# Will this change to a Trainium2 kernel pass its check?

The kernel runs 3 model parts in a row (falcon, hunyuan, whisper) on the 8 cores of one Trainium2 chip. It is written with Tile and Bass and kept as a source tree under src/, which a build step joins into one file. The check builds it, runs it in the instruction-level simulator with the race detector on, and compares the outputs with a reference. The source before the change passes.

## The change

~~~diff
--- a/src/hunyuan/ffn.py
+++ b/src/hunyuan/ffn.py
@@ -96,7 +96,7 @@
             if tt == 0:
                 k.outg[tt].share(k.exchange, o[:], "sent")
             else:
-                k.outg[tt].to_rank0(k.exchange, o[:], own=True, group="down")
+                k.outg[tt].to_rank0(k.exchange, o[:], own=True, group="rows")
     def settle(self):
         self.k.exchange.settle("down")
     def store(self, *tts):
--- a/src/schedule.py
+++ b/src/schedule.py
@@ -23,7 +23,7 @@
     down = Down(h)
     hunyuan.ffn_up(h, down, turn, load_next=lambda: load_whisper(w), load_between=lambda ap: load_k(w, ap))
     tiles = [*hunyuan.down_tiles(h), *whisper.receive_tiles(w)]
-    program.exchange.open(Block(tiles, 11 + 20))
+    program.exchange.open(Block(tiles, 11 + 21))
     whisper.take_rows(w, h.outg[0])
     whisper.start(w)
     whisper.to_x1(w, down)
--- a/src/whisper/loads.py
+++ b/src/whisper/loads.py
@@ -54,11 +54,11 @@
     co += [Load(k.w_coC, [(k.w_coC[64:128], wco[128:192])])]
     return [co, *([load] for load in k.w_cv.loads())]
 def up_weights(k):
+    k.w_up = weight(k, "w_up", UP, 2, frame="up")
+    return [k.w_up.loads()[0:2], k.w_up.loads()[2:3]]
+def last_weights(k):
     landed(k)
-    k.w_up = weight(k, "w_up", UP, 2, frame="up")
-    loads = k.w_up.loads()
-    return [loads[n : n + 2] for n in range(0, len(loads), 2)]
-def down_weights(k):
     k.w_down = weight(k, "w_down", D, 1, NM, frame="down")
-    return [[load] for load in k.w_down.loads()]
+    down = k.w_down.loads()
+    return [k.w_up.loads()[3:], down[0:2], down[2:3], down[3:4], down[4:5]]
 
--- a/src/whisper/plan.py
+++ b/src/whisper/plan.py
@@ -8,7 +8,7 @@
     co_projection, cross_mix, cross_norm, cross_out, cross_q, cross_q_tiles, cross_qc_tile, cross_scores,
     cross_exp, cross_max, cross_spread, cross_transpose, fold_cq, gather_cmix, spread_cq, swap_cq,
 )
-from src.whisper.loads import down_weights, late_weights, load_rest, up_weights
+from src.whisper.loads import last_weights, late_weights, load_rest, up_weights
 from src.whisper.mlp import exchange_partials, final_residual, gather_output, mlp, reduce_columns, up_bias
 from src.whisper.project import o_projection, residual, residual_columns
 from src.whisper.self_attn import (
@@ -94,32 +94,32 @@
     self_mix_transpose(k, (2,))
     self_mix(k, (2,))
     gather_mixC(k)
+    k.bg.loads += up_weights(k)
     k.res1 = residual(k, k.xb, 4, 0, "res1")
-    run("K10 K11 K20 K21")
+    half, total, rows = down.steps(2)
+    run("K10")
+    half()
+    run("K11 K20")
+    total()
+    run("K21")
+    rows()
     run("M0 norms")
     o_projection(k, lambda: run("T30 T31"), lambda: run("T40 K30"), lambda: run("K31"))
 def to_cross_mix(k, down):
     bg, run = k.bg, k.bg.run
+    down.settle()
     down.send(4)
-    bg.loads += up_weights(k)
-    steps = down.steps(2)
+    bg.loads += last_weights(k)
     run("T41")
     fold_cq(k)
     run("M2 K40")
     swap_k(k, 0, 4)
     run("K41")
     spread_cq(k)
-    steps.pop(0)()
-    run("T50 T51")
-    steps.pop(0)()
-    run("v_bias K50 K51")
-    steps.pop(0)()
-    down.deliver(2)
-    run("M4")
+    run("T50 T51 v_bias K50 K51 M4")
     bg.settle()
     swap_k(k, 4, 6)
-    down.settle()
-    bg.loads += down_weights(k)
+    down.deliver(2)
     cross_q(k, lambda: run("V00"))
     run("V01 V10")
     swap_cq(k)
~~~

## Review

The diff queues the first three w_up chunks before the residual, puts the last two with w_down into last_weights, and moves down.settle and down.deliver. The first question is how weight, landed and the frames named in src/whisper/loads.py place these tiles, and what landed waits for.

~~~text
$ cat -n src/whisper/loads.py | sed -n '1,66p'
1	from src.common.base import BF, NC
2	from src.common.ordering import hold
3	from src.common.stream import Load
4	from src.common.vectors import rows_load, side_by_side
5	from src.common.weights import Weight, rows_along
6	from src.whisper.config import CW, D, NF, NK, NM, UP
7	from src.whisper.frames import AHEAD, load_frames
8	def weight(k, name, cols, per=None, n=NK, **how):
9	    return Weight(k, name, rows_along(k.ins[name][:, :], n), n, cols, per, **how)
10	def load_first(k):
11	    ins, early = k.ins, "early"
12	    k.w_qkv = [weight(k, "w_" + n, CW, frame=early) for n in "qkv"]
13	    k.w_ck = weight(k, "w_ck", 320, 5, frame=early)
14	    k.mem = {f: k.ahead(f"mem{f}", [128, D], BF) for f in range(AHEAD, NF)}
15	    k.w_cv = weight(k, "w_cv", 320, 5, frame=early)
16	    k.w_oO = k.ahead("w_oO", [128, NC, CW], BF)
17	    k.w_oC = k.ahead("w_oC", [128, 2, CW], BF)
18	    k.w_cq = weight(k, "w_cq", CW, frame=early)
19	    wo = ins["w_o"][:, :].rearrange("(i r) c -> r i c", r=320)
20	    mid = ins["w_o"][:, :].rearrange("(i r) c -> i r c", r=320)[:, 128:192].rearrange("i (s q) c -> i s (q c)", q=2)
21	    w_o = [Load(k.w_oO, [(k.w_oO[:, 0::2], wo[0:128]), (k.w_oO[:, 1::2], wo[192:320])])]
22	    w_o += [Load(k.w_oC, [(k.w_oC[:].rearrange("p q c -> p (q c)"), mid)])]
23	    w_qkv = [w.load(0) for w in k.w_qkv]
24	    k.rest = [w_o, [*load_frames(k, range(AHEAD, NF)), *k.w_cq.loads()]]
25	    k.first += [load.tile[:] for load in [*w_qkv, *k.w_ck.loads(), *w_o, *k.rest[1], *k.w_cv.loads()]]
26	    k.stream.section("whisper", [vectors(k), w_qkv])
27	def load_k(k, ap):
28	    k.stream.after_arrival("w_ck", k.w_ck.loads(), ap)
29	def load_rest(k):
30	    k.stream.section("whisper_rest", k.rest)
31	def vectors(k):
32	    rows = [
33	        ("rowsA", D, ("g_a", "b_a")), ("rowsB", D, ("g_c", "b_c", "g_m", "b_m")),
34	        ("rowsO", CW, ("b_o", "b_co", "b_down")), ("b_ck", 320, ("b_ck",)), ("b_cv", 320, ("b_cv",)),
35	        ("b_cq", CW, ("b_cq",)), ("b_up", UP, ("b_up",)),
36	    ]
37	    loads = []
38	    for name, width, inputs in rows:
39	        tile = k.ahead(name, [len(inputs), width], BF)
40	        setattr(k, name, tile)
41	        loads.append(rows_load(k, tile, inputs))
42	    k.b_qkv = k.ahead("b_qkv", [1, 3 * CW], BF)
43	    return loads + [side_by_side(k, k.b_qkv, ("b_q", "b_k", "b_v"), CW)]
44	def landed(k):
45	    for ap in k.first:
46	        hold(k.nc.sync, ap)
47	    k.first = []
48	def late_weights(k):
49	    k.w_coO = k.at("w_coO", [128, NC, CW], BF)
50	    k.w_coC = k.at("w_coC", [128, 4, CW], BF)
51	    k.nc.gpsimd.memset(k.w_coC[0:64], 0.0)
52	    wco = k.ins["w_co"][:, :].rearrange("(i r) c -> r i c", r=320)
53	    co = [Load(k.w_coO, [(k.w_coO[:, 0::2], wco[0:128])]), Load(k.w_coO, [(k.w_coO[:, 1::2], wco[192:320])])]
54	    co += [Load(k.w_coC, [(k.w_coC[64:128], wco[128:192])])]
55	    return [co, *([load] for load in k.w_cv.loads())]
56	def up_weights(k):
57	    landed(k)
58	    k.w_up = weight(k, "w_up", UP, 2, frame="up")
59	    loads = k.w_up.loads()
60	    return [loads[n : n + 2] for n in range(0, len(loads), 2)]
61	def down_weights(k):
62	    k.w_down = weight(k, "w_down", D, 1, NM, frame="down")
63	    return [[load] for load in k.w_down.loads()]
~~~

landed holds the sync engine on each tile in k.first; the change moves it from before w_up to before w_down, and weight passes the frame on to Weight. Which lines of src define or pass on frames such as "up", "down" and "early"?

~~~text
$ grep -rnE 'frame|def ahead|def at\(|landed|"w_up|w_down|w_oO|w_oC|\bregion' src
src/hunyuan/config.py:19:        "w_up": cols, "b_up": vec, "w_down": rows,
src/hunyuan/plan.py:69:    k.wup = Weight(k, "w_up", rows_apart(k.ins["w_up"]), KT, HID, 3)
src/hunyuan/plan.py:102:    k.wdn = Weight(k, "w_down", rows_apart(k.ins["w_down"]), HT, D, 2)
src/hunyuan/plan.py:103:    k.stream.after_arrival("w_down", k.wdn.loads(), k.rall[:])
src/whisper/config.py:15:    for n in ("w_q", "w_k", "w_v", "w_o", "w_cq", "w_co", "w_up"):
src/whisper/config.py:23:    spec["w_down"] = (EVERY, None)
src/whisper/mlp.py:80:        row, hid = k.w_down.row(m), k.hid[:, m, :]
src/whisper/mlp.py:88:    k.drain.run("down", [k.hid, k.w_down.chunks[-1][0]], last)
src/whisper/project.py:31:    tiles = [(k.w_oO[:, r, :], k.MO[:, r, :]) for r in range(NC)]
src/whisper/project.py:32:    tiles += [(k.w_oC[:, q, :], k.MC[:, q, :]) for q in range(2)]
src/whisper/frames.py:8:def load_frames(k, fs):
src/whisper/frames.py:14:    k.stream.section("mem", [load_frames(k, range(AHEAD))])
src/whisper/frames.py:15:def turn_frames(k, f, half, ps):
src/whisper/frames.py:23:        copy(k.nc, ACT, turn_frames(k, f, half, ps), ps[:])
src/whisper/frames.py:24:def alloc_frames(k):
src/whisper/loads.py:7:from src.whisper.frames import AHEAD, load_frames
src/whisper/loads.py:12:    k.w_qkv = [weight(k, "w_" + n, CW, frame=early) for n in "qkv"]
src/whisper/loads.py:13:    k.w_ck = weight(k, "w_ck", 320, 5, frame=early)
src/whisper/loads.py:15:    k.w_cv = weight(k, "w_cv", 320, 5, frame=early)
src/whisper/loads.py:16:    k.w_oO = k.ahead("w_oO", [128, NC, CW], BF)
src/whisper/loads.py:17:    k.w_oC = k.ahead("w_oC", [128, 2, CW], BF)
src/whisper/loads.py:18:    k.w_cq = weight(k, "w_cq", CW, frame=early)
src/whisper/loads.py:21:    w_o = [Load(k.w_oO, [(k.w_oO[:, 0::2], wo[0:128]), (k.w_oO[:, 1::2], wo[192:320])])]
src/whisper/loads.py:22:    w_o += [Load(k.w_oC, [(k.w_oC[:].rearrange("p q c -> p (q c)"), mid)])]
src/whisper/loads.py:24:    k.rest = [w_o, [*load_frames(k, range(AHEAD, NF)), *k.w_cq.loads()]]
src/whisper/loads.py:44:def landed(k):
src/whisper/loads.py:57:    landed(k)
src/whisper/loads.py:58:    k.w_up = weight(k, "w_up", UP, 2, frame="up")
src/whisper/loads.py:62:    k.w_down = weight(k, "w_down", D, 1, NM, frame="down")
src/whisper/loads.py:63:    return [[load] for load in k.w_down.loads()]
src/whisper/background.py:6:from src.whisper.frames import AHEAD, alloc_frames, turn_frames
src/whisper/background.py:13:    alloc_frames(k)
src/whisper/background.py:21:            dst = turn_frames(k, f, half, pt)
src/whisper/context.py:10:        frames = dict(early=WHISPER_EARLY, up=WHISPER_UP, down=WHISPER_DOWN)
src/whisper/context.py:11:        memory = Memory(program.arena, WHISPER, WHISPER_KEPT, WHISPER_BANKS, **frames)
src/whisper/context.py:15:    def ahead(self, name, shape, dtype):
src/schedule.py:11:from src.whisper.frames import AHEAD, load_ahead, turn_ahead
src/schedule.py:16:    def ahead(*args):
src/common/arena.py:45:    def __init__(self, arena, places, kept, banks, **frames):
src/common/arena.py:48:        self.frames = {name: Frame(arena, spans) for name, spans in frames.items()}
(81 lines in all)
~~~

src/whisper/context.py:10 maps the frames to WHISPER_EARLY, WHISPER_UP and WHISPER_DOWN, and src/common/arena.py:45-48 builds a Frame from each. How does the arena hand out a place, and what does it do when two tiles claim the same bytes?

~~~text
$ cat -n src/common/arena.py | sed -n '1,75p'
1	from src.common.base import bytes_of
2	from src.common.layout import END
3	BANK = 2048
4	class Arena:
5	    def __init__(self, tc, stack):
6	        self.sbuf = stack.enter_context(tc.sbuf_pool(name="arena", bufs=1))
7	        self.psum = stack.enter_context(tc.psum_pool(name="banks", bufs=1))
8	        self.serial = 0
9	    def _name(self, name):
10	        self.serial += 1
11	        return f"{name}_{self.serial}"
12	    def tile(self, name, shape, dtype, offset):
13	        assert offset + bytes_of(shape, dtype) <= END, (name, shape, offset)
14	        return self.sbuf.tile(list(shape), dtype, name=self._name(name), offset=offset)
15	    def bank(self, name, shape, dtype, bank):
16	        return self.psum.tile(list(shape), dtype, name=self._name(name), offset=BANK * bank)
17	class Frame:
18	    def __init__(self, arena, spans):
19	        self.arena, self.spans = arena, [list(span) for span in spans]
20	    def take(self, size):
21	        for span in self.spans:
22	            if span[0] + size <= span[1]:
23	                span[0] += size
24	                return span[0] - size
25	        raise MemoryError(f"{size} bytes, left: {self.spans}")
26	    def tile(self, name, shape, dtype):
27	        return self.arena.tile(name, shape, dtype, self.take(bytes_of(shape, dtype)))
28	class Ring:
29	    def __init__(self, arena, name, shape, dtype, offset=0, n=1, banks=None):
30	        self.arena, self.name, self.shape, self.dtype = arena, name, shape, dtype
31	        self.offset, self.banks, self.turn = offset, banks, 0
32	        self.n = n if banks is None else len(banks)
33	    def next(self):
34	        k, self.turn = self.turn % self.n, self.turn + 1
35	        if self.banks is not None:
36	            return self.arena.bank(self.name, self.shape, self.dtype, self.banks[k])
37	        return self.arena.tile(self.name, self.shape, self.dtype, self.offset + k * bytes_of(self.shape, self.dtype))
38	class Turns:
39	    def __init__(self, tiles):
40	        self.tiles, self.turn = tiles, 0
41	    def next(self):
42	        self.turn += 1
43	        return self.tiles[(self.turn - 1) % len(self.tiles)]
44	class Memory:
45	    def __init__(self, arena, places, kept, banks, **frames):
46	        self.arena, self.places, self.banks = arena, places, banks
47	        self.kept = Frame(arena, kept)
48	        self.frames = {name: Frame(arena, spans) for name, spans in frames.items()}
49	        self.taken = dict.fromkeys(banks, 0)
50	    def at(self, key, shape, dtype, name=None, plus=0):
51	        return self.arena.tile(name or key, shape, dtype, self.places[key] + plus)
52	    def keep(self, name, shape, dtype, frame=None):
53	        return self.frame(frame).tile(name, shape, dtype)
54	    def frame(self, name):
55	        return self.kept if name is None else self.frames[name]
56	    def ring(self, key, shape, dtype, n=1, frame=None):
57	        if key in self.banks:
58	            return Ring(self.arena, key, shape, dtype, banks=self.banks[key])
59	        if key in self.places:
60	            return Ring(self.arena, key, shape, dtype, self.places[key], n)
61	        return Ring(self.arena, key, shape, dtype, self.frame(frame).take(n * bytes_of(shape, dtype)), n)
62	    def bank(self, key, shape, dtype, at=None, name=None):
63	        if at is None:
64	            banks = self.banks[key]
65	            at = banks[self.taken[key] % len(banks)]
66	            self.taken[key] += 1
67	        return self.arena.bank(name or key, shape, dtype, at)
~~~

In which order do the steps around the moved calls in src/whisper/plan.py run?

~~~text
$ cat -n src/whisper/plan.py | sed -n '24,100p'
24	    k.MO = k.keep("MO", [128, NC, T], BF)
25	    k.MC = k.keep("MC", [128, 2, T], BF)
26	    k.X1 = k.keep("X1", [128, NK, T], BF)
27	    k.kx = k.keep("kx", [128, HF], BF)
28	    k.kco = k.keep("kco", [128, HF], BF)
29	    k.kcr = k.keep("kcr", [128, HF], BF)
30	    k.vr = k.keep("vr", [128, NF, 192], BF)
31	    k.vo = k.keep("vo", [128, NF, 128], BF)
32	    k.CO = k.keep("CO", [128, NC, T + TC], BF)
33	    k.X2 = k.keep("X2", [128, NK // 2, 256], BF)
34	    k.ST1 = k.keep("ST1", [128, T], BF)
35	    k.ST2 = k.keep("ST2", [128, T], BF)
36	    k.Y3 = k.keep("Y3", [128, NK * T], BF)
37	    k.OUT = Rows(k.keep("OUT", [T, NC, CW], BF))
38	    shared = [
39	        k.qkc_in, k.cqc, k.MO, k.MC, k.X1, k.kx, k.kcr, k.vr, k.vo, k.CO, k.X2, k.ST1, k.ST2, k.Y3, k.OUT,
40	    ]
41	    k.received = [t[:] for t in shared if t is not k.OUT]
42	    return shared
43	def start(k):
44	    k.nc.scalar.preload_act_table_set("natural_log_exp_and_others")
45	    core_registers(k)
46	    constants(k)
47	def to_x1(k, down):
48	    k.bg = background(k)
49	    k.bg.units.update(down.units)
50	    down.ran = lambda last: setattr(k, "last", last)
51	    run, warm = k.bg.run, lambda n, bank=4: keep_warm(k, n, bank)
52	    down.tile(1)
53	    k.lnA, out = feature_columns(k, k.rowsA, "lnA", "lnA", F32)
54	    out()
55	    qkv_bias(k)
56	    hold(k.nc.sync, k.x)
57	    load_rest(k)
58	    more_constants(k)
59	    ln1_normalize(k)
60	    run("D20 D21 D22")
61	    ln1_transpose(k)
62	    out = residual_columns(k)
63	    project_qkv(k, 0)
64	    project_qkv(k, 1)
65	    out()
66	    evacuate_qk(k)
67	    k.bg.settle()
68	    swap_c(k)
69	    down.send(2)
70	    project_qkv(k, 2)
71	    k.bg.loads += late_weights(k)
72	    self_transposes(k)
73	    run("D30")
74	    self_scores(k, 0)
75	    self_scores(k, 1)
76	    evacuate_v(k)
77	    run("D31 D32")
78	    self_softmax(k, 0)
79	    self_softmax(k, 1)
80	    k.bg.settle()
81	    down.send(3)
82	    self_mix_transpose(k, (0, 1))
83	    self_mix(k, (0, 1))
84	    gather_mixO(k)
85	    row_tables(k)
86	    late_constants(k)
87	    down.finish(1)
88	    run("D40 D41")
89	    self_transposes_c(k)
90	    run("D42")
91	    self_scores(k, 2)
92	    run("k_bias own K00 K01")
93	    self_softmax(k, 2)
94	    self_mix_transpose(k, (2,))
95	    self_mix(k, (2,))
96	    gather_mixC(k)
97	    k.res1 = residual(k, k.xb, 4, 0, "res1")
98	    run("K10 K11 K20 K21")
99	    run("M0 norms")
100	    o_projection(k, lambda: run("T30 T31"), lambda: run("T40 K30"), lambda: run("K31"))
~~~

Frame.take adds sizes inside fixed spans, and Ring and tile place bytes without testing for live neighbours (arena.py:12-37); the diff shows that the old up_weights came after o_projection. arena.py:2 imports from src.common.layout. Who else lies in WHISPER_UP, and does that include a tile the earlier w_up load could cover?

~~~text
$ cat -n src/common/layout.py | sed -n '1,80p'
1	KB = 1024
2	END = 207 * KB + 512
3	SHARED = (209920, END)
4	FALCON = dict(
5	    w_up0=0, w_up1=16 * KB,
6	    x_late=0,
7	    h_in=16 * KB,
8	    w_o=32 * KB,
9	    mix_in=48 * KB,
10	    outbuf=32 * KB,
11	    own=76 * KB,
12	    h2=64 * KB,
13	    x2=80 * KB,
14	    mix_src=88 * KB,
15	    x=92 * KB, xn=100 * KB, h=108 * KB, w_qkv=124 * KB, v=148 * KB, ka=153 * KB, qa=161 * KB, pt=169 * KB,
16	    mix=181 * KB, junk=182 * KB,
17	    w_up2=92 * KB, w_up3=108 * KB, w_down1=124 * KB, w_down2=140 * KB, recv=156 * KB, part=168 * KB,
18	    rest=181 * KB,
19	)
20	FALCON_KEPT = [(189 * KB, SHARED[0])]
21	FALCON_BANKS = dict(acc=(0, 1), s0=(2,), s1=(3,), st=(4,), pv=(6, 7))
22	R4 = 0
23	R0 = R4 + 24640
24	R5 = R0 + 32768
25	E1 = R5 + 13824
26	R2 = E1 + 21440
27	R1 = R2 + 34144
28	R3 = R1 + 30976
29	E2 = R3 + 16896
30	E3 = E2 + 23904
31	HUNYUAN = dict(
32	    wmodA=156 * KB, wmodB=167 * KB, cond=180 * KB, silt=180 * KB + 352, sil=180 * KB + 384, part66=180 * KB + 416,
33	    mods=R2, bm01r=R2 + 11264, wqkv=R2 + 16896, bqkvr=R2 + 28512, hrows=R2 + 29920,
34	    bqkv=R2 - 1056, sq=R2 - 1568, ss=R2 - 1184, hT=R2, zn=R2 + 30048, z=R3 + 5632,
35	    w_o=R1, w_cq=R0, w_co=R2, qT=R4, kT=R4 + 3072, V=R4 + 6144, pt=R4 + 8288, mix=R4 + 22112,
36	    memx=R3, wckv=R5 + 8192,
37	    p=R4, cpt=R4 + 4096, mix2=R4 + 7168, mix2T=R4 + 9984, q2=R4 + 12096, x2b=R4 + 13632, csq=R4 + 15744,
38	    qc=R5, cT=R5 + 3072, x2rows=R5 + 5184, rall=R5 + 8000, x2tok=R5 + 11072, cAll=R3,
39	    w_up=R1, part=R1 + 16896, w_down=R0, hid=R0 + 22528,
40	    t4=R4, o=R4 + 5632, xb=R4 + 7168, u3=R4 + 17856, recv0=R1 + 25344, outg0=R1 + 28160, recv=R2, outg=R2 + 16896,
41	)
42	EARLY = [(E1, R2 - 1568), (E2, E3)]
43	HUNYUAN_KEPT = [(E3, SHARED[0])]
44	HUNYUAN_BANKS = dict(
45	    condT=(5,), modps=(6, 7), b01ps=(5,), bqkvps=(6,), turnh=(4,),
46	    tp=(4, 5, 6, 7),
47	    e=(0, 2),
48	    xot=(4, 5), mxt=(3, 7), acc=(0, 1, 2, 4, 5, 6),
49	    cacc=(0, 1), cs=(3, 4, 7, 3, 0, 1, 4, 7), css=(2,), ctp=(5,), cpv=(6,), m2t=(2,), coacc=(0, 1, 7),
50	    mean=(3,), var=(4,), gps=(6,), bps=(5,), xps=(6, 7),
51	    up=(0, 1, 2, 3, 4, 5), dn=(6, 7, 6, 0, 1, 2) + (0, 1) * 4 + (0, 1, 3, 5),
52	)
53	WHISPER = dict(
54	    mem0=R1 + 16896, mem1=R1 + 19456, mem2=R1 + 22016,
55	    memT=R1, w_coO=R0 + 22528, w_coC=R0 + 25088,
56	    P0=E1 + 17280, P1=E2,
57	)
58	WHISPER_EARLY = [(E1, R2), (E2, E3), (R4 + 9280, R4 + 17856)]
59	WHISPER_UP = [(E1 + 7680, E1 + 17280), (E2 + 17280, E2 + 19840), (E2 + 3200, E2 + 5760)]
60	WHISPER_DOWN = [(R2, R2 + 7680), (E2 + 5760, E2 + 10880)]
61	WHISPER_BESIDE = [(R3, E2), (R1 + 7680, R1 + 16896), (R5, R5 + 11072), (R4 + 17856, R0), (R0 + 31744, R5),
62	                  (R0 + 16896, R0 + 22528), (R2 + 16896, R2 + 19712)]
63	WHISPER_BEHIND = [(R1 + 16896, R1 + 25344)]
64	WHISPER_TAIL = [(R1, R1 + 7680)]
65	WHISPER_KEPT = WHISPER_BESIDE + WHISPER_BEHIND + WHISPER_TAIL
66	WHISPER_BANKS = dict(
67	    lnA=(5,), hT=(7, 5), b_qkv=(2,), xres=(3,), qk=(6,), v=(7,),
68	    qkT=(5,), qkcT=(7,), s=(6, 5, 7), sPT=(6,), smix=(5,),
69	    ahead=(2, 0, 1), memT=(0, 1), kv=(2, 3, 4), kv_late=(6, 7),
70	    x=(5, 6), gram=(7,),
71	    cqrows=(0,), cqgb=(5,), cq=(7,), cqT=(7,), cqcT=(5,),
72	    cs=(0, 3), PT=(0, 1, 3, 4), norm=(0,), co=(2,), coc=(5,),
73	    upgb=(4,), x2t=(7,), up=(0, 1, 2, 3, 4), dn=(7, 5, 0), ln3=(6,), red=(4,),
74	)
75	def _apart(what, spans):
76	    spans = sorted(spans)
77	    for (_, end), (start, _) in zip(spans, spans[1:]):
78	        assert end <= start, (what, end, start)
79	def _of(places, **sizes):
80	    return [(places[key], places[key] + size) for key, size in sizes.items()]
~~~

layout.py:58-59 shows WHISPER_UP, (E1+7680, E1+17280), (E2+17280, E2+19840) and (E2+3200, E2+5760), lying inside the spans of WHISPER_EARLY. Hazards so far: early tiles read after w_up is placed, and a lost wait of the sync engine. What do the K and V units in background read?

~~~text
$ cat -n src/whisper/background.py | sed -n '1,80p'
1	from src.common.base import ALU, BF, F32, block
2	from src.common.evacuate import ACT, DVE, copy, shift
3	from src.common.ordering import scoped
4	from src.common.planner import Background
5	from src.whisper.config import HF, NF, NK
6	from src.whisper.frames import AHEAD, alloc_frames, turn_frames
7	from src.whisper.vectors import vector_units
8	def background(k):
9	    clash = lambda pending, name: pending[:1] == "T" and name[0] not in "TD" and pending[1] == name[1]
10	    return Background(k.stream, kv_units(k), clash, lambda: k.last)
11	def kv_units(k):
12	    nc = k.nc
13	    alloc_frames(k)
14	    k.kn = k.keep("kn", [128, 2 * HF], BF)
15	    k.vn = k.keep("vn", [128, NF, 320], BF)
16	    k.b_ckf = k.keep("b_ckf", [128, 3])
17	    k.kv = "kv"
18	    def transpose(f, half):
19	        def unit():
20	            pt = k.bank("memT", [128, 5, 128], BF)
21	            dst = turn_frames(k, f, half, pt)
22	            return lambda: copy(nc, (DVE, ACT)[half], dst, pt[:])
23	        return unit
24	    def k_heads(f, n):
25	        cell = {}
26	        dst, bias = k.kn[:, block(NF * n + f)], k.b_ckf[:, n : n + 1]
27	        cols = slice(192 * n, 192 * n + 128)
28	        def multiply(half):
29	            of_mem = lambda a: k.memT[f][:, a, :]
30	            k.last = k.w_ck.stationary(nc, cell["ps"][:], of_mem, cols, range(5 * half, 5 * half + 5))
31	        def first():
32	            cell["ps"] = k.bank(k.kv, [128, 128], F32)
33	            multiply(0)
34	        def second():
35	            multiply(1)
36	            ps = cell["ps"]
37	            return lambda: shift(nc, (DVE, ACT)[n], dst, ps[:], bias)
38	        def whole():
39	            first()
40	            return second()
41	        return first, second, whole
42	    def k_middle(f):
43	        def unit():
44	            ps = k.bank(k.kv, [128, 128], F32)
45	            for a in range(NK):
46	                for b in range(2):
47	                    nc.tensor.matmul(
48	                        ps[64 * b : 64 * b + 64, :], lhsT=k.w_ck.row(a)[:, 128:192], rhs=k.memT[f + b][:, a, :],
49	                        start=a == 0, stop=a == NK - 1,
50	                    )
51	            def out():
52	                for b in range(2):
53	                    half = slice(64 * b, 64 * b + 64)
54	                    shift(nc, ACT, k.kco[0:64, block(f + b)], ps[half, :], k.b_ckf[half, 2:3])
55	            return out
56	        return unit
57	    def v_block(f):
58	        cell = {}
59	        def first():
60	            cell["ps"] = ps = k.bank(k.kv, [128, 320], F32)
61	            k.last = k.w_cv.moving(nc, ps[:], lambda a: k.memT[f][:, a, :], ts=range(0, 5))
62	        def second():
63	            ps = cell["ps"]
64	            k.last = k.w_cv.moving(nc, ps[:], lambda a: k.memT[f][:, a, :], ts=range(5, NK))
65	            return lambda: nc.vector.tensor_tensor(out=k.vn[:, f, :], in0=ps[:], in1=k.b_cvb[:], op=ALU.add)
66	        return [first, second]
67	    k_bias, norms, own, v_bias = vector_units(k)
68	    units = dict(k_bias=k_bias, norms=norms, own=own, v_bias=v_bias)
69	    for f in range(NF):
70	        v = v_block(f)
71	        for n in range(2):
72	            if f >= AHEAD:
73	                units[f"T{f}{n}"] = transpose(f, n)
74	            for part, unit in zip(("a", "b", ""), k_heads(f, n)):
75	                units[f"K{f}{n}{part}"] = unit
76	            units[f"V{f}{n}"] = v[n]
77	        if f % 2 == 0:
78	            units[f"M{f}"] = k_middle(f)
79	    return units
80	@scoped
~~~

K and M units read w_ck (background.py:30, 48), T units for f from AHEAD up turn frames, and V units read w_cv (lines 61-64). background.py:4 imports Background from src.common.planner. When does it issue the groups of loads, and can a group go out before the reads of the early tiles under it?

~~~text
$ cat -n src/common/planner.py | sed -n '68,147p'
68	        for o in avail:
69	            found = [(s + cost, s, eng) for eng, (cost, _) in o.ways.items() if (s := self._start(o, eng)) is not None]
70	            if found:
71	                _, start, eng = min(found)
72	                able.setdefault(eng, []).append((start, o))
73	                first[eng] = min(first.get(eng, start), start)
74	        assert able, "planner: every available op waits for a PSUM bank, such as " + avail[0].name
75	        eng = min(first, key=first.get)
76	        start, o = min(
77	            ((start, o) for start, o in able[eng] if start <= first[eng] + 0.02), key=lambda so: (so[1].prio, so[1].seq)
78	        )
79	        return o, eng, start
80	    def run(self):
81	        waits, users, avail, held = {}, {}, [], {}
82	        for o in self.ops:
83	            pending = [d for d in o.deps if d.end is None]
84	            for d in pending:
85	                users.setdefault(d, []).append(o)
86	            if pending:
87	                waits[o] = len(pending)
88	            else:
89	                avail.append(o)
90	        self.ops = []
91	        while avail:
92	            o, eng, start = self._pick(avail)
93	            avail.remove(o)
94	            for tag in o.opens:
95	                turn = self.turn[tag]
96	                held[o, tag], self.slots[tag][turn] = turn, None
97	                self.turn[tag] = (turn + 1) % len(self.slots[tag])
98	            cost, emit = o.ways[eng]
99	            o.engine, o.end = eng, start + cost
100	            self.clock[eng] = o.end
101	            self.log.append((start, o.end, eng, o.name))
102	            o.last = emit()
103	            if o.pace:
104	                wait_for(self.tc, o.last, o.pace.last, "pacing")
105	            for opener, tag in o.closes:
106	                assert (opener, tag) in held, f"planner: {o.name} closes {opener.name}, which holds no bank"
107	                self.slots[tag][held.pop((opener, tag))] = o.end + SEM_US
108	            for u in users.get(o, ()):
109	                waits[u] -= 1
110	                if not waits[u]:
111	                    del waits[u]
112	                    avail.append(u)
113	        assert not waits, "planner: unreachable ops, such as " + next(iter(waits)).name
114	def in_order(words, jobs):
115	    for word in words.split():
116	        jobs[word[0]](*map(int, word[1:]))
117	class Background:
118	    def __init__(self, stream, units, clash, mark):
119	        self.stream, self.units, self.clash, self.mark = stream, units, clash, mark
120	        self.evacuate, self.pending = None, ""
121	        self.loads = []
122	    def run(self, names, load=True):
123	        for name in names.split():
124	            assert not self.clash(self.pending, name), (self.pending, name)
125	            with self.stream.nc.named_scope("bg_" + name):
126	                after = self.units.pop(name)()
127	            self.settle()
128	            self.evacuate, self.pending = after, name
129	            if self.loads and load:
130	                self.stream.behind(self.loads.pop(0), self.mark())
131	    def settle(self):
132	        if self.evacuate:
133	            self.evacuate()
134	        self.evacuate, self.pending = None, ""
~~~

Background.run issues one group of loads per named unit, so the new groups 0:2 and 2:3 go out after K10 and K11 (planner.py:122-130), before K20 and K21 read w_ck, and T41 and later units release the rest. The diff also changes the group of to_rank0 in deliver from down to rows in src/hunyuan/ffn.py. Which tiles do steps, send, deliver and settle touch there?

~~~text
$ cat -n src/hunyuan/ffn.py | sed -n '36,115p'
36	    for kt in range(KT):
37	        for ht in range(HT):
38	            up_matmul(k, ups[ht], 0, ht, [kt])
39	        if kt in meanwhile:
40	            meanwhile[kt]()
41	    for ht in range(HT):
42	        up_finish(k, ups[ht], 0, ht)
43	@scoped
44	def up_second(k, ht):
45	    up = k.bank("up", [128, 8, HALF], F32)
46	    up_matmul(k, up, 1, ht)
47	    up_finish(k, up, 1, ht)
48	class Down:
49	    def __init__(self, k):
50	        self.k, self.parts, self.rows = k, {}, {}
51	        self.ran = lambda last: None
52	        self.units = {f"D{tt}{c}": (lambda tt=tt, c=c: self.chunk(tt, c)) for tt in range(NT) for c in range(3)}
53	    def chunk(self, tt, c):
54	        k, nc = self.k, self.k.nc
55	        if c == 0:
56	            key, plus = (("part", 0), ("part", 2816), ("part", 5632), ("recv", 0), ("recv0", 0), ("recv0", 0))[tt]
57	            self.parts[tt] = k.at(key, [128, D], BF, "part", plus=plus)
58	        part, cols = self.parts[tt], slice(512 * c, min(512 * c + 512, D))
59	        d = k.bank("dn", [128, 512], F32)[:, 0:cols.stop - cols.start]
60	        self.ran(k.wdn.moving(nc, d, lambda ht: k.hid[tt // 3][:, tt % 3, ht, :], cols))
61	        return lambda: copy(nc, ACT, part[:, cols], d)
62	    def send(self, tt):
63	        k, how = self.k, dict(rearrange="R p (S n) -> S p R n", sizes={"n": SL})
64	        with k.nc.named_scope(f"down_send{tt}"):
65	            k.exchange.broadcast(k.recv[tt][:], self.parts[tt][:], "down" if tt else "sent", **how)
66	    def tile(self, tt):
67	        with self.k.nc.named_scope(f"down_tile{tt}"):
68	            for c in range(3):
69	                self.chunk(tt, c)()
70	        self.send(tt)
71	    def finish(self, tt):
72	        for step in self.steps(tt):
73	            step()
74	        self.deliver(tt)
75	    def steps(self, tt):
76	        k, nc = self.k, self.k.nc
77	        r, cell = k.recv[tt], {}
78	        def half():
79	            cell["t4"] = k.t4.next()
80	            nc.vector.tensor_tensor(cell["t4"][:], r[:, 0:4, :], r[:, 4:8, :], ALU.add)
81	            if tt:
82	                hold(nc.sync, r[:])
83	        def total():
84	            t4 = cell["t4"]
85	            nc.vector.tensor_tensor(t4[:, 0:2, :], t4[:, 0:2, :], t4[:, 2:4, :], ALU.add)
86	            nc.vector.tensor_tensor(t4[:, 0, :], t4[:, 0, :], t4[:, 1, :], ALU.add)
87	        def rows():
88	            t4, o = cell["t4"], k.o.next()
89	            self.rows[tt] = o
90	            nc.vector.tensor_tensor(t4[:, 1, :], t4[:, 0, :], k.gsl[:], ALU.mult)
91	            nc.vector.tensor_tensor(o[:], t4[:, 1, :], k.x2tok[:, tt, :], ALU.add)
92	        return [under(nc, f"down_finish{tt}", step) for step in (half, total, rows)]
93	    def deliver(self, tt):
94	        k, o = self.k, self.rows[tt]
95	        with k.nc.named_scope(f"down_deliver{tt}"):
96	            if tt == 0:
97	                k.outg[tt].share(k.exchange, o[:], "sent")
98	            else:
99	                k.outg[tt].to_rank0(k.exchange, o[:], own=True, group="down")
100	    def settle(self):
101	        self.k.exchange.settle("down")
102	    def store(self, *tts):
103	        k = self.k
104	        with k.nc.named_scope("down_store"):
105	            for _, rank in arms(k.tc, ENG.SP):
106	                if rank == 0:
107	                    for tt in tts:
108	                        k.outg[tt].store(k.nc.sync, k.out[block(tt), :])
~~~

The overlap of WHISPER_UP with the early tiles turns on sizes. Which values do AHEAD, NF, NK, NM, UP, CW and HF have, and which frame does ahead use?

~~~text
$ grep -rnE '^(AHEAD|NF|NK|NM|UP|CW|D|HF|T|NC|BF)\b.*=|^[A-Z, 0-9]+ = |def ahead|early|load_first|load_ahead|outg\b.*=|def (to_rank0|share|settle|behind|hold)\b|k\.ahead|keep\(name|"(rows|down)"' src
src/main.py:7:SPECS = (("falcon", spec_falcon), ("hunyuan", spec_hunyuan), ("whisper", spec_whisper))
src/hunyuan/cross.py:34:    k.memT = k.keep("memT", [128, 8, M_TXT], BF, "early")
src/hunyuan/cross.py:35:    k.kz, k.kn = ([k.keep(f"{name}{i}", [128, 2, E], dtype, "early") for i in range(2)] for name, dtype in (("kz", F32), ("kn", BF)))
src/hunyuan/cross.py:36:    k.kc = k.keep("kc", [128, 2, M_TXT], BF, "early")
src/hunyuan/cross.py:37:    k.vc = k.keep("vc", [128, 2, 2, E + 1], BF, "early")
src/hunyuan/config.py:2:T, D, H, E = 768, 1408, 16, 88
src/hunyuan/config.py:3:KT = D // 128
src/hunyuan/config.py:4:NT = T // 128
src/hunyuan/config.py:6:HID = 6144 // 8
src/hunyuan/config.py:7:HT = HID // 128
src/hunyuan/config.py:8:SL = D // 8
src/hunyuan/config.py:9:OWN = T // 8
src/hunyuan/config.py:10:HALF = OWN // 2
src/hunyuan/config.py:11:SCALE = 0.106600358
src/hunyuan/config.py:12:EPS = 1e-6
src/hunyuan/norm2.py:31:    k.s3, k.m5 = (k.keep(name, [128, KT, 2], BF) for name in ("s3", "m5"))
src/hunyuan/plan.py:15:from src.hunyuan.vectors import plan_early_vectors
src/hunyuan/plan.py:17:    plan = [plan_early_vectors(k), plan_wqkv(k)]
src/hunyuan/plan.py:34:    k.x1T = k.keep("x1T", [128, KT, OWN], F32, "early")
src/hunyuan/plan.py:35:    k.x1b = k.keep("x1b", [128, KT, OWN], BF, "early")
src/hunyuan/plan.py:36:    k.mixT = k.keep("mixT", [128, KT, OWN], BF, "early")
src/hunyuan/plan.py:37:    k.u = k.ring("u", [128, 4, HALF], F32, 4, "early")
src/hunyuan/plan.py:55:    k.outg = [Rows(k.at("outg0", [128, 8, SL], BF))]
src/hunyuan/plan.py:120:    k.outg += [Rows(k.at("outg", [128, 8, SL], BF, plus=2816 * i)) for i in range(1, NT)]
src/hunyuan/vectors.py:6:def plan_early_vectors(k):
src/hunyuan/vectors.py:18:def early_vector_steps(k):
src/hunyuan/mod.py:6:HALVES = ((slice(0, 128), slice(0, 1)), (slice(0, 48), slice(1, 2)))
src/hunyuan/attention.py:16:WARM = 7
src/hunyuan/attention.py:17:PARTS = (range(0, 512), range(512, T))
src/hunyuan/ffn.py:65:            k.exchange.broadcast(k.recv[tt][:], self.parts[tt][:], "down" if tt else "sent", **how)
src/hunyuan/ffn.py:99:                k.outg[tt].to_rank0(k.exchange, o[:], own=True, group="down")
src/hunyuan/ffn.py:100:    def settle(self):
src/hunyuan/ffn.py:101:        self.k.exchange.settle("down")
src/hunyuan/ahead.py:20:    bias_steps, early_vector_steps, head_vector_steps, late_vector_steps, plan_late_vectors,
src/hunyuan/ahead.py:70:    vectors = at_once("vectors", early_vector_steps(k), [loaded], 50.4)
src/hunyuan/ahead.py:103:    k.Kall = k.keep("Kall", [128, 8, 2, M_TXT], BF, "early")
src/hunyuan/ahead.py:104:    k.Vall = k.keep("Vall", [128, 8, 2, 2, E + 1], BF, "early")
src/hunyuan/ahead.py:105:    k.mixg = [k.keep(f"mixg{hf}", [HALF, 8, SL], BF, "early") for hf in range(2)]
src/hunyuan/context.py:7:        memory = Memory(program.arena, HUNYUAN, HUNYUAN_KEPT, HUNYUAN_BANKS, early=EARLY)
src/hunyuan/oproj.py:17:    k.xown = k.keep("xown", [OWN, D], BF, "early")
(148 lines in all)
~~~

ffn.py:56 puts parts[3] at recv, so w_down lies over the source of send(3); send uses group down at ffn.py:65, and deliver(2) may share group rows. The sizes and ahead stay open, since the list was cut. What are the whisper sizes and the groups of its exchanges?

~~~text
$ grep -rnE '^[A-Z][A-Z, 0-9]* = |k\.ahead\(|, "early"|early\b.*(keep|frame)|exchange\.|\.settle\(|to_rank0|group=|landed|k\.w_up|self\.keep|D5[0-2]|down\.(send|finish|deliver|steps|store)' src/whisper
src/whisper/cross_attn.py:51:    k.exchange.pair(moves, "local")
src/whisper/cross_attn.py:163:    k.exchange.broadcast(k.CO[:], k.cmix[:], "local", repeat="R p t -> S p R t")
src/whisper/config.py:2:T = 96
src/whisper/config.py:3:D = 1280
src/whisper/config.py:4:NK = 10
src/whisper/config.py:5:CW = 160
src/whisper/config.py:6:HF = 768
src/whisper/config.py:7:NF = 6
src/whisper/config.py:8:UP = 640
src/whisper/config.py:9:NM = 5
src/whisper/config.py:10:EPS = 1e-5
src/whisper/config.py:11:SCALE = 0.125
src/whisper/config.py:12:NA, NB, TC = 60, 36, 48
src/whisper/mlp.py:33:            slots.append((out, k.w_up.row(a)[:, m::NM], k.X2[:, a // 2, x], False, a == NK - 1))
src/whisper/mlp.py:92:    k.exchange.broadcast(k.Y3[:], src, "local", rearrange="R (S s) f -> S (R s) f", sizes=dict(s=16))
src/whisper/mlp.py:109:    k.OUT.to_rank0(k.exchange, k.yc[:])
src/whisper/project.py:70:    k.mark[name + "s"] = k.exchange.cc.last_trigger
src/whisper/project.py:85:    k.exchange.broadcast(ST[: 4 * NC], rows[:], "local", repeat="R q t -> S (R q) t")
src/whisper/project.py:87:    k.exchange.broadcast(
src/whisper/frames.py:7:AHEAD = 3
src/whisper/frames.py:20:    k.memT[f] = k.keep(f"memT{f}", [128, NK, 128], BF, "early")
src/whisper/plan.py:67:    k.bg.settle()
src/whisper/plan.py:69:    down.send(2)
src/whisper/plan.py:80:    k.bg.settle()
src/whisper/plan.py:81:    down.send(3)
src/whisper/plan.py:87:    down.finish(1)
src/whisper/plan.py:103:    down.send(4)
src/whisper/plan.py:105:    steps = down.steps(2)
src/whisper/plan.py:117:    down.deliver(2)
src/whisper/plan.py:119:    bg.settle()
src/whisper/plan.py:121:    down.settle()
src/whisper/plan.py:127:    bg.settle()
src/whisper/plan.py:132:        bg.settle()
src/whisper/plan.py:163:    for step in (*down.steps(3), *down.steps(4)):
src/whisper/plan.py:165:    run("D50 D51")
src/whisper/plan.py:166:    k.bg.settle()
src/whisper/plan.py:170:    down.store(0, 1, 2)
src/whisper/plan.py:173:    run("D52")
src/whisper/plan.py:174:    k.bg.settle()
src/whisper/plan.py:175:    down.send(5)
(62 lines in all)
~~~

The lines give 2560 bytes for a w_down chunk (D=1280, BF), NM=5 and AHEAD=3, while run pops the fifth new group after T50, before T51 reads frame 5. That needs proof of what lies at E2+8320. Which frame does ahead use, and which tile does T51 read?

~~~text
$ grep -rnE 'def ahead\(|self\.memory\.|load_first|turn_ahead|load_ahead|k\.mem\[|k\.mem =|\.mem\b|memT\{f\}|keep\(name|keep\(.*"early"\)$|def behind|whisper.*load|return self.*early|def alloc_frames|k\.at\("memT' src
src/hunyuan/cross.py:34:    k.memT = k.keep("memT", [128, 8, M_TXT], BF, "early")
src/hunyuan/cross.py:36:    k.kc = k.keep("kc", [128, 2, M_TXT], BF, "early")
src/hunyuan/cross.py:37:    k.vc = k.keep("vc", [128, 2, 2, E + 1], BF, "early")
src/hunyuan/norm2.py:31:    k.s3, k.m5 = (k.keep(name, [128, KT, 2], BF) for name in ("s3", "m5"))
src/hunyuan/plan.py:34:    k.x1T = k.keep("x1T", [128, KT, OWN], F32, "early")
src/hunyuan/plan.py:35:    k.x1b = k.keep("x1b", [128, KT, OWN], BF, "early")
src/hunyuan/plan.py:36:    k.mixT = k.keep("mixT", [128, KT, OWN], BF, "early")
src/hunyuan/ahead.py:103:    k.Kall = k.keep("Kall", [128, 8, 2, M_TXT], BF, "early")
src/hunyuan/ahead.py:104:    k.Vall = k.keep("Vall", [128, 8, 2, 2, E + 1], BF, "early")
src/hunyuan/oproj.py:17:    k.xown = k.keep("xown", [OWN, D], BF, "early")
src/whisper/project.py:18:    scaled = k.keep(name + "_g", [80, 2, T])
src/whisper/project.py:25:        final = k.keep(name + "_f", [80, 2, T])
src/whisper/project.py:39:    half = k.keep(name + "h", [80, 2, T], BF)
src/whisper/project.py:54:    raw = k.keep(name + "r", [80, 2, T], BF)
src/whisper/project.py:62:    st = k.keep(name + "_st", [T, 2])
src/whisper/project.py:63:    junk = k.keep(name + "_junk", [T, T])
src/whisper/project.py:71:    full = k.keep(name + "f", [80, 2, T])
src/whisper/project.py:77:    parts = k.keep(name + "_parts", [T, 2, 2], BF)
src/whisper/project.py:83:    rows = k.keep(name + "_rows", [4, T], BF)
src/whisper/project.py:93:    st = k.keep(name + "_tot", [T, 4])
src/whisper/project.py:107:    rstd = k.keep(name + "_rstd", [T, 1])
src/whisper/frames.py:10:    return [Load(k.mem[f], [(k.mem[f][:], rows[:, f])]) for f in fs]
src/whisper/frames.py:11:def load_ahead(k):
src/whisper/frames.py:12:    k.mem = {f: k.at(f"mem{f}", [128, D], BF) for f in range(AHEAD)}
src/whisper/frames.py:16:    k.last = turn(k.nc, [(ps[:, a, :], k.mem[f][:, 5 * half + a :: NK]) for a in range(5)], k.ident)
src/whisper/frames.py:19:def turn_ahead(k, f):
src/whisper/frames.py:20:    k.memT[f] = k.keep(f"memT{f}", [128, NK, 128], BF, "early")
src/whisper/frames.py:24:def alloc_frames(k):
src/whisper/frames.py:26:        k.memT[f] = k.at("memT", [128, NK, 128], BF, f"memT{f}", plus=2560 * (f - AHEAD))
src/whisper/plan.py:11:from src.whisper.loads import down_weights, late_weights, load_rest, up_weights
src/whisper/vectors.py:84:    cols = k.keep(name, [128, NK, n], dtype)
src/whisper/loads.py:7:from src.whisper.frames import AHEAD, load_frames
src/whisper/loads.py:10:def load_first(k):
src/whisper/loads.py:14:    k.mem = {f: k.ahead(f"mem{f}", [128, D], BF) for f in range(AHEAD, NF)}
src/whisper/context.py:15:    def ahead(self, name, shape, dtype):
src/whisper/context.py:16:        tile = self.keep(name, shape, dtype, "early")
src/schedule.py:11:from src.whisper.frames import AHEAD, load_ahead, turn_ahead
src/schedule.py:12:from src.whisper.loads import load_first as load_whisper, load_k
src/schedule.py:16:    def ahead(*args):
src/schedule.py:21:    hunyuan.to_x2(h, lambda: load_ahead(w))
(46 lines in all)
~~~

The lines show mem3 to mem5 in early (context.py:16) and T51 reading mem5 (frames.py:16); memT0 to memT2 join early through turn_ahead, likely before load_first, as the order of the calls was not shown. What does Tile do when a tile is placed over one that a later instruction still reads?

~~~text
$ grep -rnE 'overlap|offset=|released|stale|same (bytes|address|offset)|still (read|live|in use)|use.after|deadlock' docs
(library or docs, not printed)
~~~

The docs grep did not show how Tile treats a tile placed over one still read; that point stays open. The shown lines put the fifth w_down chunk on the bytes of mem5, likely, and its load ahead of T51, which reads mem5. Group names and the open count also stay open. Does the check refuse that order as a wait that cannot end?

## Verdict

1. The change places w_up before the residual and w_down before T41. Its groups go out after K10, K11, T41, M2, K40, K41 and T50, one per unit (planner.py:129-130).
2. If memT0 to memT2 join early first (frames.py:20; the order was not read), they fill E1 to E1+7680. The three w_qkv tiles of 3200 bytes end at E1+17280, w_ck takes E1+17280 and E2, and mem3, mem4 and mem5 of 2560 bytes start at E2+3200, E2+5760 and E2+8320 (loads.py:12-14, layout.py:58).
3. w_up chunks 0 to 2 cover w_qkv, which project_qkv likely finished reading. Chunks 3 and 4 cover w_oO and mem3; they leave after T41, behind o_projection.
4. WHISPER_DOWN gives R2 three chunks, and chunks 3 and 4 start at E2+5760 and E2+8320 (layout.py:60). Chunk 3 covers mem4 and leaves after K41, behind T41. Chunk 4 covers mem5 and leaves after T50.
5. T51 still reads mem5 (frames.py:16). Before the change down_weights followed T51; now nothing does that work, and landed covers loads, not these reads.
6. The load needs mem5 released, yet its last reader stands later in the order. Tile likely finds a wait that never ends; a bad read is the alternative, as Tile's rule was not read.
7. Open: the groups down and rows, the count 11+21, and the source of send(4) after the earlier settle. Step 4 weighs most.

Forecast: deadlock.

## The check

~~~text
tile_stack_falcon_hunyuan_whisper.py: 52 modules, 3746 lines
E   concourse.bass_interp.DeadlockException: Deadlock detected!
E   Tile P0_903_18866 (needed by I-18867, InstActivation from src/common/softmax.py:7) is waiting for a slot of tag 'offset=88512 bytes=3072 bufs=1 align_bytes=32' of pool 'arena' (bufs=1); live tiles on the bytes of that tag's free slots: w_ck_670_13873.
E   Tile w_up_832_16485 (needed by I-16509, InstDMACopy from src/common/stream.py:32) is waiting for a slot of tag 'offset=78912 bytes=2560 bufs=1 align_bytes=32' of pool 'arena' (bufs=1); live tiles on the bytes of that tag's free slots: w_q_667_13870.
E   If tiles on the same bytes must be live at the same time, give one of them other bytes, for example with offset= or a larger ring window.
Core 0 deadlocked waiting for tile slot P0_903_18866 (space=SB, bytes=393216, tag=Some("offset=88512 bytes=3072 bufs=1 align_bytes=32_arena_95")) in I-18867
Core 0 deadlocked waiting for tile slot w_up_832_16485 (space=SB, bytes=327680, tag=Some("offset=78912 bytes=2560 bufs=1 align_bytes=32_arena_95")) in I-16509
(cores stuck: [0]; every core's waits and its program are in check.log)
1 failed
~~~

## Finding the cause

The check answered with a cycle of tile slots: w_up_832 at 78912 waits for w_q_667, and P0_903 waits for w_ck_670. landed holds nc.sync on k.first, which has the w_qkv loads (loads.py:25, 44-47). What does hold in src emit, which other lines fill k.first, and where is the w_up load issued?

~~~text
$ grep -rnE 'def hold|k\.first|w\.first|def behind|def after_arrival|def landed|landed\(|up_weights|last_weights|engine_nop|nop\(' src
src/whisper/plan.py:11:from src.whisper.loads import last_weights, late_weights, load_rest, up_weights
src/whisper/plan.py:97:    k.bg.loads += up_weights(k)
src/whisper/plan.py:112:    bg.loads += last_weights(k)
src/whisper/loads.py:25:    k.first += [load.tile[:] for load in [*w_qkv, *k.w_ck.loads(), *w_o, *k.rest[1], *k.w_cv.loads()]]
src/whisper/loads.py:44:def landed(k):
src/whisper/loads.py:45:    for ap in k.first:
src/whisper/loads.py:47:    k.first = []
src/whisper/loads.py:56:def up_weights(k):
src/whisper/loads.py:59:def last_weights(k):
src/whisper/loads.py:60:    landed(k)
src/common/stream.py:34:    def after_arrival(self, name, loads, ap):
src/common/stream.py:38:    def behind(self, loads, inst):
src/common/ordering.py:7:def hold(engine, ap):
src/common/ordering.py:8:    return engine.keepalive_nop([engine.lower_ap(ap)])
~~~

The lines show hold emits keepalive_nop (ordering.py:7-8), k.first filled at loads.py:25, and landed called at loads.py:60 alone; they did not show where the w_up load is issued, but the check names stream.py:32. The verdict put the failure on mem5, which the messages do not name. Does landed before w_up end this cycle?

The message names w_up_832 at offset 78912, which waits for a slot on whose bytes w_q_667 is live, and P0_903, which waits for w_ck_670. Both held tiles are in k.first (loads.py:25). landed emits a keepalive_nop on nc.sync for each of these tiles (loads.py:44-47, ordering.py:7-8), and that use keeps them live. The change moved landed from up_weights into last_weights (loads.py:60), while plan.py:97 now queues the first three w_up loads, which Background.run issues after K10 and K11. The w_up load, likely also on nc.sync, needs the bytes of w_q, which stay live until the hold further down that queue; the hold cannot be reached before the load. P0 over w_ck is stuck behind the same holds. The first forecast named the right answer but a wrong cause.

~~~diff
--- a/src/whisper/loads.py
+++ b/src/whisper/loads.py
@@ -54,10 +54,10 @@
     co += [Load(k.w_coC, [(k.w_coC[64:128], wco[128:192])])]
     return [co, *([load] for load in k.w_cv.loads())]
 def up_weights(k):
+    landed(k)
     k.w_up = weight(k, "w_up", UP, 2, frame="up")
     return [k.w_up.loads()[0:2], k.w_up.loads()[2:3]]
 def last_weights(k):
-    landed(k)
     k.w_down = weight(k, "w_down", D, 1, NM, frame="down")
     down = k.w_down.loads()
     return [k.w_up.loads()[3:], down[0:2], down[2:3], down[3:4], down[4:5]]
~~~

The slot cycle of w_up over w_q and of P0 over w_ck should go away, because every hold then stands before the first w_up load. The check likely passes; the groups down and rows and the load of w_down before T51 remain the places that could still fail.

~~~text
tile_stack_falcon_hunyuan_whisper.py: 52 modules, 3746 lines
E   concourse.bass_interp.DeadlockException: Deadlock detected!
E   Tile part_923_19548 (needed by I-19564, InstTensorCopy from src/common/evacuate.py:4) is waiting for a slot of tag 'offset=152160 bytes=2816 bufs=1 align_bytes=32' of pool 'arena' (bufs=1); all of that tag's slots are held by part_816_16387.
E   Tile warm_931_19608 (needed by I-19609, InstMatmult from src/common/tensor.py:16) is waiting for a slot of tag 'offset=6144 bytes=2048 bufs=1 align_bytes=32' of pool 'banks' (bufs=1); all of that tag's slots are held by dn_925_19557.
E   If the tiles on a line above must be live at the same time, raise bufs= for their tag or give some of them another tag.
E   If tiles on the same bytes must be live at the same time, give one of them other bytes, for example with offset= or a larger ring window.
Core 0 deadlocked waiting for tile slot part_923_19548 (space=SB, bytes=360448, tag=Some("offset=152160 bytes=2816 bufs=1 align_bytes=32_arena_95")) in I-19564
Core 0 deadlocked waiting for tile slot warm_931_19608 (space=PSUM, bytes=262144, tag=Some("offset=6144 bytes=2048 bufs=1 align_bytes=32_banks_98")) in I-19609
(cores stuck: [0]; every core's waits and its program are in check.log)
1 failed
~~~

The slot cycle over w_q and w_ck is gone. Now part_923 at 152160 waits for part_816; ffn.py:56 puts both parts[4] and parts[5] at recv0. The change put down.settle ahead of down.send(4). What follows in plan.py up to D50 and send(5), and where does another settle stand?

~~~text
$ cat -n src/whisper/plan.py | sed -n '104,183p'
104	    run("K21")
105	    rows()
106	    run("M0 norms")
107	    o_projection(k, lambda: run("T30 T31"), lambda: run("T40 K30"), lambda: run("K31"))
108	def to_cross_mix(k, down):
109	    bg, run = k.bg, k.bg.run
110	    down.settle()
111	    down.send(4)
112	    bg.loads += last_weights(k)
113	    run("T41")
114	    fold_cq(k)
115	    run("M2 K40")
116	    swap_k(k, 0, 4)
117	    run("K41")
118	    spread_cq(k)
119	    run("T50 T51 v_bias K50 K51 M4")
120	    bg.settle()
121	    swap_k(k, 4, 6)
122	    down.deliver(2)
123	    cross_q(k, lambda: run("V00"))
124	    run("V01 V10")
125	    swap_cq(k)
126	    cross_q_tiles(k)
127	    bg.settle()
128	    k.kv = "kv_late"
129	    k.res2 = residual(k, k.x1f, 5, 2, "res2", more=6)
130	    def value(f, load=True, swap=1):
131	        run(" ".join(unit for unit in ("V%d0" % f, "V%d1" % f) if unit in bg.units), load=load)
132	        bg.settle()
133	        if swap:
134	            swap_v(k, f + 1 - swap, f + 1)
135	    value(0, swap=0)
136	    value(1, swap=2)
137	    value(2)
138	    run("V30")
139	    cross_scores(k, 0)
140	    cross_max(k, 0)
141	    value(3)
142	    cross_qc_tile(k)
143	    cross_exp(k, 0)
144	    cross_scores(k, 1)
145	    cross_max(k, 1)
146	    cross_exp(k, 1)
147	    k.nc.scalar.preload_act_table_set("gelu_apprx_tanh_and_others")
148	    value(4, load=False)
149	    cross_transpose(k, 0, 0)
150	    cross_transpose(k, 0, 1)
151	    cross_norm(k, 0)
152	    value(5, load=False)
153	    cross_transpose(k, 1, 0)
154	    cross_transpose(k, 1, 1)
155	    cross_norm(k, 1)
156	    cross_mix(k, [(0, f) for f in range(6)] + [(1, f) for f in range(5)])
157	    cross_spread(k)
158	    cross_mix(k, [(1, 5)], last=True)
159	    cross_out(k)
160	    gather_cmix(k)
161	def to_output(k, down):
162	    run = k.bg.run
163	    for step in (*down.steps(3), *down.steps(4)):
164	        step()
165	    run("D50 D51")
166	    k.bg.settle()
167	    keep_warm(k, 4, 6)
168	    co_projection(k, lambda: keep_warm(k, 3, 3), lambda: keep_warm(k, 2, 3))
169	    hold(k.nc.sync, k.X2[:])
170	    down.store(0, 1, 2)
171	    final_residual(k)
172	    up_bias(k)
173	    run("D52")
174	    k.bg.settle()
175	    down.send(5)
176	    down.deliver(3)
177	    down.deliver(4)
178	    down.store(3, 4)
179	    keep_warm(k, 5, 6)
180	    mlp(k)
181	    exchange_partials(k)
182	    down.finish(5)
183	    down.store(5)
~~~

plan.py:110-111 settles before send(4), and no other line from 104 to 183 settles group down; steps(4) at line 163 reads recv[4], D50 at line 165 takes recv0. Which code defines the exchange's groups, settle, open and to_rank0?

~~~text
$ grep -rnE 'class (Exchange|Block|Rows|Kept)|def (settle|open|broadcast|to_rank0|share|close|pair|send|release|gather|_.*|done)\(self|group|\.settle\(|"(rows|down|sent)"|wait_inc|Block\(' src/common
src/common/evacuate.py:25:    def __init__(self, tc):
src/common/evacuate.py:27:    def _sem(self, engine):
src/common/handover.py:3:class Rows:
src/common/handover.py:4:    def __init__(self, tile):
src/common/handover.py:6:    def __getitem__(self, key):
src/common/handover.py:8:    def share(self, exchange, src, group=None):
src/common/handover.py:9:        exchange.broadcast(self.tile[:], src, group, repeat="R p f -> S p R f")
src/common/handover.py:10:    def to_rank0(self, exchange, src, lanes=reaching, cut=slice(None), **how):
src/common/arena.py:5:    def __init__(self, tc, stack):
src/common/arena.py:9:    def _name(self, name):
src/common/arena.py:18:    def __init__(self, arena, spans):
src/common/arena.py:29:    def __init__(self, arena, name, shape, dtype, offset=0, n=1, banks=None):
src/common/arena.py:39:    def __init__(self, tiles):
src/common/arena.py:45:    def __init__(self, arena, places, kept, banks, **frames):
src/common/stream.py:11:    def __init__(self, tc):
src/common/stream.py:15:    def _sem(self):
src/common/stream.py:20:        total = [16 * sum(len(load.parts) for load in group) for group in plan]
src/common/stream.py:21:        done = {(sem, n): [load.tile for load in group] for sem, n, group in zip(sems, total, plan)}
src/common/stream.py:24:            for sem, group in zip(sems, plan):
src/common/stream.py:25:                for load in group:
src/common/tensor.py:7:        mm = nc.tensor.matmul(out, lhsT=lhsT, rhs=rhs, start=opens, stop=last, skip_group_check=True)
src/common/constants.py:5:    def __init__(self, nc, arena):
src/common/vectors.py:5:    def __init__(self, k, title, vectors):
src/common/weights.py:9:    def __init__(self, k, key, src, n, cols, per=None, whole=False, plus=0, name=None, frame=None):
src/common/weights.py:35:    def _ends(self, ts, last):
src/common/exchange.py:6:class Block(NamedTuple):
src/common/exchange.py:19:    def __init__(self, slot):
src/common/exchange.py:24:class Exchange:
src/common/exchange.py:25:    def __init__(self, tc, stack):
src/common/exchange.py:29:    def _leave(self, failed, *_):
src/common/exchange.py:32:    def open(self, block):
src/common/exchange.py:35:        opened = self.tc.collective(replica_groups=CHIP, sems=block.slots, shared_outs=[t[:] for t in block.tiles])
src/common/exchange.py:37:        self.slots, self.groups = list(self.cc.sems), {}
src/common/exchange.py:38:    def close(self):
src/common/exchange.py:40:            for name in self.groups:
src/common/exchange.py:41:                self.settle(name)
src/common/exchange.py:46:    def _group(self, name):
src/common/exchange.py:49:        if name not in self.groups:
src/common/exchange.py:50:            self.groups[name] = Group(self.slot())
src/common/exchange.py:51:        return self.groups[name], dict(local_sem=self.groups[name].slot)
(81 lines in all)
~~~

The lines placed the groups in src/common/exchange.py: _group opens a Group with a slot on first use of a name (lines 46-51), and close settles the groups left. How do slots count against Block's number?

~~~text
$ cat -n src/common/exchange.py | sed -n '1,80p'
1	from concourse import bass
2	from contextlib import ExitStack
3	from typing import NamedTuple, Sequence
4	from src.common.base import CHIP, NC
5	from src.common.topology import address_of, arms, mask_of, reaching
6	class Block(NamedTuple):
7	    tiles: list
8	    slots: int
9	class Move(NamedTuple):
10	    lanes: Sequence
11	    pieces: list
12	    @staticmethod
13	    def of(lanes, src, to):
14	        return Move(lanes, [(src, to)])
15	def arrivals(plan, rank):
16	    moves = [move for sender in range(NC) for move in plan(sender)]
17	    return sum(len(m.lanes) for m in moves if any(to == rank for _, dsts in m.pieces for to, _ in dsts))
18	class Group:
19	    def __init__(self, slot):
20	        self.slot, self.due, self.sources = slot, dict.fromkeys(range(NC), 0), {r: [] for r in range(NC)}
21	    def sent(self, rank, count, aps):
22	        self.due[rank] += count
23	        self.sources[rank] += aps
24	class Exchange:
25	    def __init__(self, tc, stack):
26	        self.tc, self.nc = tc, tc.nc
27	        self.cc = self.block = None
28	        stack.push(self._leave)
29	    def _leave(self, failed, *_):
30	        if failed is None:
31	            self.close()
32	    def open(self, block):
33	        self.close()
34	        self.block = ExitStack()
35	        opened = self.tc.collective(replica_groups=CHIP, sems=block.slots, shared_outs=[t[:] for t in block.tiles])
36	        self.cc = self.block.enter_context(opened)
37	        self.slots, self.groups = list(self.cc.sems), {}
38	    def close(self):
39	        if self.block is not None:
40	            for name in self.groups:
41	                self.settle(name)
42	            self.block.close()
43	        self.block = None
44	    def slot(self):
45	        return self.slots.pop(0)
46	    def _group(self, name):
47	        if name is None:
48	            return None, {}
49	        if name not in self.groups:
50	            self.groups[name] = Group(self.slot())
51	        return self.groups[name], dict(local_sem=self.groups[name].slot)
52	    def broadcast(self, out, src, group=None, alone=False, **pattern):
53	        slot = self.slot()
54	        group, local = self._group(group)
55	        count = self.cc.remote_dma_broadcast_einops(out, src, remote_sem=slot, **pattern, **local)
56	        for rank in range(NC) if group else ():
57	            group.sent(rank, self.nc.gpsimd.remote_dma_broadcast_local_sem_inc, [src])
58	        self.cc.wait_inc(slot, count, acquire=[out], block_collective=alone)
59	    def send(self, slot, plan, group=None, then=None, engines=()):
60	        group, local = self._group(group)
61	        seen = set()
62	        for arm, rank in arms(self.tc, *engines):
63	            taken, moves, sources = 0, [], []
64	            for lanes, pieces in plan(rank):
65	                mask = mask_of(lanes)
66	                assert not mask & taken, (rank, lanes)
67	                taken |= mask
68	                aimed = []
69	                for src, dsts in pieces:
70	                    to = [(dst, address_of(arm, core, lanes)) for core, dst in dsts]
71	                    aimed.append(([src], [bass.Dst(dst, rid=pa.rid, pnc=pa.pnc, write_sem=slot.sem) for dst, pa in to]))
72	                    sources.append(src)
73	                if len(aimed) == 1:
74	                    moves.append(bass.RemoteDMATransfer(dma_engine_mask=mask, srcs=aimed[0][0], dsts=aimed[0][1]))
75	                else:
76	                    how = dict(pieces=aimed, alu_op=bass.HOSTGEN_ALU_COPY)
77	                    moves.append(bass.RemoteDMATransfer(dma_engine_mask=mask, **how))
78	            if moves:
79	                self.cc.remote_dma_fused(moves, **local)
80	            if rank not in seen and group:
~~~

A Group keeps a due count and sources per rank (exchange.py:18-23), each new name pops one more slot (lines 46-51), so a new group rows accounts for 11+21; close settles what is left. Does settle wait on the whole due count, reset it, and free the sources such as parts[4]?

~~~text
$ cat -n src/common/exchange.py | sed -n '80,125p'
80	            if rank not in seen and group:
81	                group.sent(rank, bin(taken).count("1"), sources)
82	            seen.add(rank)
83	            if then:
84	                then(rank)
85	    def deliver(self, plan, group, aps):
86	        slot, due = self.slot(), [arrivals(plan, rank) for rank in range(NC)]
87	        assert len(set(due)) == 1, due
88	        self.send(slot, plan, group)
89	        self.arrived(slot, due[0], aps)
90	    def pair(self, moves, group):
91	        by_parity = [moves(0), moves(1)]
92	        share = 16 // len(by_parity[0])
93	        def plan(rank):
94	            return [
95	                Move(range(n * share, (n + 1) * share), [(src, [(rank ^ flip, dst)]) for dst, src in pieces])
96	                for n, (flip, pieces) in enumerate(by_parity[rank % 2])
97	            ]
98	        self.deliver(plan, group, [dst for parity in by_parity for _, pieces in parity for dst, _ in pieces])
99	    def to_rank0(self, place, src, lanes=reaching, group=None, own=False, then=None, engines=()):
100	        slot = self.slot()
101	        senders = range(0 if own else 1, NC)
102	        def plan(rank):
103	            return [Move.of(lanes(rank, 0), src, [(0, place(rank))])] if rank in senders else []
104	        def arrived(rank):
105	            if rank == 0:
106	                self.arrived(slot, arrivals(plan, 0), [place(r) for r in senders])
107	                if then:
108	                    then()
109	        self.send(slot, plan, group, arrived, engines)
110	    def arrived(self, slot, count, aps):
111	        self.cc.wait_inc(slot, count, acquire=aps)
112	    def settle(self, name):
113	        group = self.groups[name]
114	        due, group.due = group.due, dict.fromkeys(range(NC), 0)
115	        if not any(due.values()):
116	            return
117	        sources, group.sources = group.sources, {r: [] for r in range(NC)}
118	        if len(set(due.values())) == 1:
119	            every = []
120	            for ap in (ap for r in range(NC) for ap in sources[r]):
121	                if not any(ap is one for one in every):
122	                    every.append(ap)
123	            self._settled(group, due[0], every)
124	            return
125	        for _, rank in arms(self.tc):
~~~

settle waits on the whole due count, resets it and hands the sources back (exchange.py:112-124), so a second settle of down is possible. The sources of deliver are rows o taken by k.o.next (ffn.py:88), and rows now has no settle but close. How many buffers has k.o, and which settles stand in src?

~~~text
$ grep -rnE 'k\.o =|ring\("o"|ring\("t4"|settle\("|\.settle\(\)|exchange\.settle|down\.settle|k\.o\.next|exchange\.(open|close)|"sent"|"rows"' src
src/hunyuan/cross.py:41:    k.exchange.broadcast(k.Kall[0:E], k.kc[0:E], "sent", repeat="R p h k -> S p R h k")
src/hunyuan/cross.py:42:    k.exchange.broadcast(k.Vall[:], k.vc[:], "sent", repeat="R p t h e -> S p R t h e")
src/hunyuan/norm2.py:55:    k.exchange.broadcast(k.x2tok[:], k.x2rows[:], "sent", rearrange="R (t j) (S n) -> S (R j) t n", sizes={"j": 16, "n": SL})
src/hunyuan/plan.py:56:    k.exchange.open(Block([*k.cAll, k.rall, k.x2tok, k.recv[0], k.outg[0]], 8))
src/hunyuan/plan.py:98:        k.exchange.broadcast(k.cAll[0][:, :, k0:k1, :], k.cT[:, 0, k0:k1, :], "sent", repeat="R p m t -> S p R m t")
src/hunyuan/plan.py:100:    k.exchange.broadcast(k.rall[:], k.rstd[:], "sent", repeat="R p t -> S p R t")
src/hunyuan/plan.py:101:    k.exchange.broadcast(k.cAll[1][:], k.cT[:, 1, :, :], "sent", repeat="R p m t -> S p R m t")
src/hunyuan/attention.py:90:                k.mixg[hf][:], unit(2 * hf)["mix"][:], "sent", alone=hf == 1,
src/hunyuan/ffn.py:10:    k.t4 = k.ring("t4", [128, 4, SL], F32, 2)
src/hunyuan/ffn.py:11:    k.o = k.ring("o", [128, SL], BF, NT)
src/hunyuan/ffn.py:65:            k.exchange.broadcast(k.recv[tt][:], self.parts[tt][:], "down" if tt else "sent", **how)
src/hunyuan/ffn.py:88:            t4, o = cell["t4"], k.o.next()
src/hunyuan/ffn.py:97:                k.outg[tt].share(k.exchange, o[:], "sent")
src/hunyuan/ffn.py:99:                k.outg[tt].to_rank0(k.exchange, o[:], own=True, group="rows")
src/hunyuan/ffn.py:101:        self.k.exchange.settle("down")
src/hunyuan/ahead.py:89:    settled = f.settle("settle_parts", "all", f.copied[3, 3], 9.0, 8.5)
src/hunyuan/ahead.py:106:    k.exchange.open(Block([k.Kall, k.Vall, *k.mixg, outbuf], 6))
src/whisper/plan.py:67:    k.bg.settle()
src/whisper/plan.py:80:    k.bg.settle()
src/whisper/plan.py:110:    down.settle()
src/whisper/plan.py:120:    bg.settle()
src/whisper/plan.py:127:    bg.settle()
src/whisper/plan.py:132:        bg.settle()
src/whisper/plan.py:166:    k.bg.settle()
src/whisper/plan.py:174:    k.bg.settle()
src/whisper/plan.py:184:    k.exchange.settle("local")
src/schedule.py:26:    program.exchange.open(Block(tiles, 11 + 21))
src/common/planner.py:55:        return self.op(name, {"pool": (0.1, lambda: self.exchange.settle(group))}, [a], prio, scope=name)
src/common/planner.py:127:            self.settle()
src/falcon/down.py:74:        k.outbuf[NS - 1].to_rank0(k.exchange, k.own[NS - 1][:], lanes, group="sent")
src/falcon/plan.py:22:    k.exchange.open(Block([k.h_mid, k.h_in, *k.mix_in, *k.h2, *k.st2], 21))
src/falcon/plan.py:50:    k.exchange.close()
src/falcon/plan.py:54:    k.exchange.open(Block([*k.recv, *k.outbuf[: NS - 1], *tiles], 3 * NS + NS + len(tiles)))
~~~

k.o has NT buffers, one for each of the six tiles (hunyuan/ffn.py:11, config.py:4), so rows without a settle makes no o wait for reuse. The settles found for group down are the one at plan.py:110, ahead of send(4), and that of close. Does a second down.settle at the start of to_output, before D50, free parts[4]?

The message names part_923 at offset 152160, held by part_816. With R1 at 126816, recv0 at R1+25344 is 152160 (layout.py:22-27, 40), and ffn.py:56 puts both parts[4] and parts[5] there. send(4) at plan.py:111 enters parts[4] as a source of group down (exchange.py:55-57). A source is handed back by settle (exchange.py:112-123). The change moved down.settle from before w_down to plan.py:110, ahead of send(4), and no settle of down stands between send(4) and D50 at plan.py:165; close comes later. So the copy of D50 waits for a release that follows it. warm_931 waits for the PSUM bank dn_925, likely the input of the copy of D51, which stands behind that of D50. The cure adds a settle before D50 and keeps the early one.

~~~diff
--- a/src/whisper/plan.py
+++ b/src/whisper/plan.py
@@ -160,6 +160,7 @@
     gather_cmix(k)
 def to_output(k, down):
     run = k.bg.run
+    down.settle()
     for step in (*down.steps(3), *down.steps(4)):
         step()
     run("D50 D51")
~~~

The settle waits for send(4) alone and frees parts[4], so part_923 and, behind it, warm_931 should get their slots and the build should go on. The check likely passes; the w_down chunk over mem5, issued before T51, is the point that could still fail.

~~~text
tile_stack_falcon_hunyuan_whisper.py: 52 modules, 3747 lines
Relative error of output 0 in the simulator: 4.741e-03
Relative error of output 1 in the simulator: 5.486e-03
Relative error of output 2 in the simulator: 7.074e-03
1 passed
~~~

The fix was run again with one part left out at a time (lines of the changed kernel):
- src/whisper/loads.py:57: not needed, the check passes without it.
- src/whisper/loads.py:60: needed; without it: E   concourse.bass_interp.DeadlockException: Deadlock detected!
- src/whisper/plan.py:163: needed; without it: E   concourse.bass_interp.DeadlockException: Deadlock detected!

What is left of the fix, which passes:

~~~diff
--- a/src/whisper/loads.py
+++ b/src/whisper/loads.py
@@ -57,7 +57,6 @@
     k.w_up = weight(k, "w_up", UP, 2, frame="up")
     return [k.w_up.loads()[0:2], k.w_up.loads()[2:3]]
 def last_weights(k):
-    landed(k)
     k.w_down = weight(k, "w_down", D, 1, NM, frame="down")
     down = k.w_down.loads()
     return [k.w_up.loads()[3:], down[0:2], down[2:3], down[3:4], down[4:5]]
--- a/src/whisper/plan.py
+++ b/src/whisper/plan.py
@@ -160,6 +160,7 @@
     gather_cmix(k)
 def to_output(k, down):
     run = k.bg.run
+    down.settle()
     for step in (*down.steps(3), *down.steps(4)):
         step()
     run("D50 D51")
~~~

## Why

The change breaks the build in two places. landed moved into last_weights, so its nc.sync hold on w_q came after the first w_up load, issued behind K10 onto w_q's bytes; the first run names w_up_832 waiting for w_q_667. Separately, down.settle moved ahead of send(4), leaving parts[4] an unsettled source of group down when D50 wrote parts[5] at the same recv0; the second run names part_923 held by part_816. Leaving out either remaining part of the fix brought a deadlock back.

The verdict's answer was right but its cause wrong: it blamed w_down over mem5 before T51, an order that stayed in the passing version.

Here a hold on w_q after the w_up load failed, while a hold ahead of it or none held, given a settle between send(4) and D50.

Read before the verdict: src/whisper/loads.py:1-66, src/common/arena.py:1-75, src/whisper/plan.py:24-100, src/common/layout.py:1-80, src/whisper/background.py:1-80, src/common/planner.py:68-147, src/hunyuan/ffn.py:36-115.
